# Will this change to a Trainium2 kernel pass its check?

The kernel runs 3 model parts in a row (aimv2, helium, llama1b) on the 8 cores of one Trainium2 chip. It is written with Tile and Bass and kept as a source tree under src/, which a build step joins into one file. The check builds it, runs it in the instruction-level simulator with the race detector on, and compares the outputs with a reference. The source before the change passes.

## The change

~~~diff
--- a/src/common/arena.py
+++ b/src/common/arena.py
@@ -20,12 +20,12 @@
     rows=(0, 1, 2, 3), q=4, k=5, v=6, table=7,
     scores=(0, 1, 2, 3), weights=(4, 7), mix=(5, 6), project=(7, 1, 2, 3),
     gate=(4, 4, 6, 4), up=(5, 5, 7, 5), hidden=(0, 1), down=((6, 7), (2, 3), (2, 3), (2, 3)),
-    fold=(2, 6, 2, 2), out=(2, 3, 0, 3),
+    fold=(2, 6, 2, 0), out=(2, 3, 0, 3),
 )
 HELIUM = SimpleNamespace(
     norm=(1, 0), raw=(6, 6, 4), swapped=(7, 7, 5), scores=((6, 7), (6, 7), (4, 5)), weights=(0, 1), project=(2, 6, 7),
 )
-LLAMA1B = SimpleNamespace(chain=3, qkv=2, past=2, values=2, keys=(4, 5))
+LLAMA1B = SimpleNamespace(chain=3, qkv=2, past=2, values=2, keys=(2, 3, 4, 5))
 class Arena:
     def __init__(self, nc, stack):
         self.nc = nc
--- a/src/helium/loads.py
+++ b/src/helium/loads.py
@@ -8,11 +8,13 @@
         src = k.ins[f"helium_w_{name}"][first : first + 1024, :].rearrange("(k p) c -> p k c", p=P)
         loads.append((w, w[:, :, c : c + n], src))
     return loads
-def load_angles(k, b, after):
+def load_angles(k, b):
     loads = [(raw, raw[:], k.ins[name][:, :].rearrange("(t p) c -> p t c", p=P)) for raw, name in ((b.cosn, "helium_cos"), (b.sinn, "helium_sin"))]
-    k.stream.load("load_angles", loads, after=after)
+    k.stream.load("load_angles", loads)
 def load_front(k, b, after):
-    k.stream.load("load_helium", rows(k, b, 0) + rows(k, b, 1), after=after)
+    low, high = rows(k, b, 0), rows(k, b, 1)
+    k.stream.load("load_helium", low[:1] + high, after=after)
+    k.stream.load("load_helium_kv", low[1:], queue="scalar", after=after)
 def load_back(k, b, after):
     src = k.ins["helium_w_o"][:, :].rearrange("(k p) c -> p k c", p=P)
     k.stream.load("load_helium_o", pieces(b.wo, b.wo[:], src, 8), after=after)
--- a/src/llama1b/cache.py
+++ b/src/llama1b/cache.py
@@ -19,5 +19,5 @@
     lane.over(bank, c.keysT)
 def steps(k, c):
     act, dve = (k.act, k.nc.scalar.copy), (k.dve, k.nc.vector.tensor_copy)
-    return [(turn, c, 2 * i, BANKS[i % 2], *(act, dve)[i % 2]) for i in range(4)]
+    return [(turn, c, 2 * i, BANKS[i], *(act, dve)[i % 2]) for i in range(4)]
 
--- a/src/llama1b/scores.py
+++ b/src/llama1b/scores.py
@@ -42,7 +42,7 @@
         nc.tensor.matmul(new[0:ROWS, 0:SEQS], c.spread[:, j * ROWS : (j + 1) * ROWS], c.knew[:], start=j == 0, stop=False)
     c.at["scored new"] = pe.add(nc.tensor.matmul(new[0:ROWS, 0:SEQS], ident[0:ROWS, 0:ROWS], k.consts.own_key[:], start=False, stop=True))
     pe.over(c.spread, c.knew, c.keysT, past, new)
-def weights(k, c):
+def exponents(k, c):
     nc, act, dve = k.nc, k.act, k.dve
     past, new = k.bank[PASTS], k.bank[NEW]
     dve.wait(c.at["scored"])
@@ -54,9 +54,11 @@
     act.wait(n)
     act.add(softmax.exponents(nc, c.weights[:, 0:PAST], past[0:ROWS, :], c.nmax[:, 2:3], c.rsum[:, 0:1]))
     n = act.add(softmax.exponents(nc, c.weights[:, PAST:], new[0:ROWS, 0:SEQS], c.nmax[:, 2:3], c.rsum[:, 1:2]))
-    k.give(n, PASTS, NEW)
+    c.at["powered"] = k.give(n, PASTS, NEW)
     act.over(past, new, c.nmax)
-    dve.wait(n)
+def divide(k, c):
+    nc, dve = k.nc, k.dve
+    dve.wait(c.at["powered"])
     n = dve.add(nc.vector.tensor_tensor(c.rsum[:, 2:3], c.rsum[:, 0:1], c.rsum[:, 1:2], ALU.add))
     dve.wait(n)
     c.at["weighed"] = softmax.divide(k, c.weights[:], c.rsum[:, 2:3], c.rinv[:])
--- a/src/schedule.py
+++ b/src/schedule.py
@@ -45,11 +45,11 @@
     return [
         (a_loads.load_entry, a),
         (consts.first,), CUT,
-        (a_loads.load_index,), (a_loads.load_mlp, a),
+        (a_loads.load_index,), (a_loads.load_mlp, a), (h_loads.load_angles, b),
         (warm, 7, 4), (turn, a, 0), (copy, a, 0, dve), (squares, a, 0), (warm, 7, 3), CUT,
         (gains.turn, 7, 1), CUT,
         (turn, a, 1), (copy, a, 1, dve), (squares, a, 1), (turn, a, 2), (copy, a, 2, dve), (squares, a, 2),
-        (turn, a, 3), (copy, a, 3, dve), (squares, a, 3), (warm, 7, 1), (a_norm.roots, a),
+        (turn, a, 3), (copy, a, 3, dve), (squares, a, 3), (warm, 7, 1), (a_norm.roots, a), (l_loads.load_cache, c, "k", [0], []),
         (a_loads.load_own, a),
         (consts.rest,), (h_weights.constants, b), CUT,
     ]
@@ -74,7 +74,7 @@
         (project, a, 1), (send_x1, a, 1), gain(dve, a.wg, range(3)), (mix, a, 0),
         (project, a, 2), (send_x1, a, 2), (send_mix, a, 0), gain(dve, a.wg, range(3, 8)), gain(act, a.wu, range(2)),
         (project, a, 3), (send_x1, a, 3), gain(dve, a.wu, range(4, 8)), gain(act, a.wu, range(2, 4)), (warm, 4, 6),
-        (sq, a, 1, dve), (h_loads.load_angles, b, [a.x1R[1]]), (h_loads.load_front, b, [a.x1R[1]]),
+        (sq, a, 1, dve), (h_loads.load_front, b, [a.x1R[1]]),
         (up, a, 1, 0), (sums, a, 1), (roots, a, 1), (up, a, 1, 1), (activate, a, 1),
         (up, a, 2, 0), (sq, a, 2, dve), (turn, a, 1), (h_weights.twice, b), (sums, a, 2), (roots, a, 2), (warm, 2, 1),
         (down, a, 1, dve, act), (send_down, a, 1),
@@ -91,26 +91,28 @@
     swap, values, table, rotate, own = h_qkv.swap, h_qkv.values, h_norm.table, h_qkv.rotate, h_project.own_columns
     mix = lambda t: [(h_att.mix, b, t, 0), (h_att.mix, b, t, 1), (h_att.send, b, t)]
     return [
-        (sq, a, b, 0, act), (h_loads.load_back, b, [a.zR[0]]), (l_loads.load_queries, c, [a.zR[0]]), (l_loads.load_cache, c, "k", [0], [a.zR[0]]),
+        (sq, a, b, 0, act), (h_loads.load_back, b, [a.zR[0]]), (l_loads.load_queries, c, [a.zR[0]]),
         (products, a, b, 0, 0), (sums, b, 0), (roots, b, 0), (products, a, b, 0, 1), (rounded, b, 0), (values, b, 0), (swap, b, 0), (table, b, 0),
         (turn, a, 3), (rotate, b, 0), (own, a, b, 0), (warm, 4, 3),
         (scores, b, 0, 0), (scores, b, 0, 1), (fold, a, 2), (send_z, a, 2), (warm, 4, 3), (divide, b, 0, 0), (weights, b, 0, 0, dve), (warm, 4, 1),
         (divide, b, 0, 1), (weights, b, 0, 1, dve), (warm, 4, 1), *mix(0),
-        (down, a, 3, dve, act), (send_down, a, 3), (a_up.squares, a, 0, act), (up, a, 0, 0), (a_up.sums, a, 0), (a_up.roots, a, 0), (a_fold.rows, a, 1),
+        (down, a, 3, dve, act), (send_down, a, 3), (a_up.squares, a, 0, act), (up, a, 0, 0), (a_fold.rows, a, 1),
         (sq, a, b, 1, dve), (products, a, b, 1, 0), (sums, b, 1), (roots, b, 1), (products, a, b, 1, 1), (rounded, b, 1), (values, b, 1),
+        (a_up.sums, a, 0), (a_up.roots, a, 0),
         (h_project.run, b, 0), (l_loads.load_front, c, [b.mixR[0]]), (l_loads.load_cache, c, "k", [1], [b.mixR[0]]),
-        (swap, b, 1), (l_enter.pick, b, c), (l_enter.send, c), (table, b, 1), (rotate, b, 1), (own, a, b, 1), (fold, a, 3), (send_z, a, 3),
-        (up, a, 0, 1), (a_up.activate, a, 0), keys[0], (scores, b, 1, 0), (scores, b, 1, 1), (a_fold.rows, a, 2), (a_fold.rows, a, 3),
-        (turn, a, 0), (divide, b, 1, 0), (divide, b, 1, 1), keys[1], (warm, 3, 2),
+        (swap, b, 1), (l_enter.pick, b, c), (l_enter.send, c), (table, b, 1), (rotate, b, 1), (own, a, b, 1),
+        (scores, b, 1, 0), (scores, b, 1, 1), keys[0], (fold, a, 3), (send_z, a, 3), keys[1], (up, a, 0, 1), (a_fold.rows, a, 2),
         (l_enter.gain, c), (l_loads.load_cache, c, "v", [0, 1], [c.xR]), (l_loads.load_back, c, [c.xR]),
-        (l_qkv.products, c, 0), (l_enter.sums, c), (l_enter.roots, c), (l_qkv.tables, c), (l_qkv.scale_tables, c), (l_qkv.products, c, 1),
-        (l_qkv.rotate, c), (weights, b, 1, 0, act), (weights, b, 1, 1, act), keys[2], keys[3], *mix(1), (outputs.send_first, a, b), (outputs.store_first, a, b),
-        (l_scores.spread, c), (warm, 2, 2), (l_scores.scores, c), (sq, a, b, 2, dve), (l_scores.weights, c),
-        (products, a, b, 2, 0), (sums, b, 2), (products, a, b, 2, 1), (rounded, b, 2), (l_mix.turn, c), (roots, b, 2), (values, b, 2), (swap, b, 2),
-        (l_mix.values, c), (table, b, 2), (rotate, b, 2), (own, a, b, 2), (warm, 6, 1), (l_mix.lift, c), (l_mix.send, c),
+        (divide, b, 1, 0), (divide, b, 1, 1), (l_qkv.products, c, 0), (l_enter.sums, c), (l_enter.roots, c), (a_up.activate, a, 0),
+        (l_qkv.tables, c), (l_qkv.scale_tables, c), (l_qkv.products, c, 1),
+        (l_qkv.rotate, c), (weights, b, 1, 0, act), (weights, b, 1, 1, act), keys[2], keys[3],
+        (l_scores.spread, c), *mix(1), (outputs.send_first, a, b), (turn, a, 0), (a_fold.rows, a, 3), (l_scores.scores, c), (sq, a, b, 2, dve),
+        (l_scores.exponents, c), (products, a, b, 2, 0), (sums, b, 2), (roots, b, 2), (products, a, b, 2, 1), (l_scores.divide, c), (rounded, b, 2),
+        (l_mix.turn, c), (table, b, 2), (swap, b, 2), (values, b, 2),
+        (l_mix.values, c), (rotate, b, 2), (own, a, b, 2), (warm, 6, 2), (l_mix.lift, c), (l_mix.send, c),
         (scores, b, 2, 0), (scores, b, 2, 1), (down, a, 0, dve, act), (send_down, a, 0), (divide, b, 2, 0), (divide, b, 2, 1),
-        (weights, b, 2, 0, dve), (weights, b, 2, 1, act), *mix(2), (l_project.run, b, c), (h_project.run, b, 1), (fold, a, 0), (a_fold.rows, a, 0),
-        (warm, 3, 6), (h_project.run, b, 2),
+        (weights, b, 2, 0, dve), (weights, b, 2, 1, act), *mix(2), (outputs.store_first, a, b), (l_project.run, b, c), (h_project.run, b, 1), (fold, a, 0),
+        (a_fold.rows, a, 0), (warm, 3, 2), (h_project.run, b, 2),
         (outputs.send_last, a, b, c), (outputs.store_last, a, b, c),
     ]
 
~~~

## Review

The change moves step order in the schedule. This look opens the schedule before the change: which steps stand in which order, and how are the lists joined and cut?

~~~text
$ cat -n src/schedule.py | sed -n '1,80p'
1	from contextlib import ExitStack
2	from src import outputs
3	from src.aimv2 import attention as a_att
4	from src.aimv2 import fold as a_fold
5	from src.aimv2 import loads as a_loads
6	from src.aimv2 import mlp_down as a_down
7	from src.aimv2 import mlp_up as a_up
8	from src.aimv2 import norm as a_norm
9	from src.aimv2 import plan as a_plan
10	from src.aimv2 import project as a_project
11	from src.aimv2 import qkv as a_qkv
12	from src.common import arena, consts, exchange, gains
13	from src.common.core import Core
14	from src.common.play import CUT, play
15	from src.common.warm import warm
16	from src.helium import attention as h_att
17	from src.helium import loads as h_loads
18	from src.helium import norm as h_norm
19	from src.helium import plan as h_plan
20	from src.helium import project as h_project
21	from src.helium import qkv as h_qkv
22	from src.helium import weights as h_weights
23	from src.llama1b import cache as l_cache
24	from src.llama1b import enter as l_enter
25	from src.llama1b import loads as l_loads
26	from src.llama1b import mix as l_mix
27	from src.llama1b import plan as l_plan
28	from src.llama1b import project as l_project
29	from src.llama1b import qkv as l_qkv
30	from src.llama1b import scores as l_scores
31	def run(tc, ins, outs):
32	    with ExitStack() as stack:
33	        k = Core(tc, ins, outs, stack)
34	        a = a_plan.Plan(k.arena)
35	        b = h_plan.Plan(k.arena, a.receive_end)
36	        c = l_plan.Plan(k.arena, b.work_end, b.receive_end)
37	        k.gains = gains.Gains(k.arena, k.consts.end, arena.CONSTS_END)
38	        with exchange.opened(tc, a.received + b.received + c.received, 32) as k.exchange, tc.manual_schedule():
39	            play(k, "enter", enter(k, a, b, c))
40	            play(k, "aimv2", aimv2(k, a, b, c))
41	            play(k, "helium", helium(k, a, b, c))
42	def enter(k, a, b, c):
43	    dve = k.dve
44	    turn, copy, squares = a_norm.turn, a_norm.copy, a_norm.squares
45	    return [
46	        (a_loads.load_entry, a),
47	        (consts.first,), CUT,
48	        (a_loads.load_index,), (a_loads.load_mlp, a),
49	        (warm, 7, 4), (turn, a, 0), (copy, a, 0, dve), (squares, a, 0), (warm, 7, 3), CUT,
50	        (gains.turn, 7, 1), CUT,
51	        (turn, a, 1), (copy, a, 1, dve), (squares, a, 1), (turn, a, 2), (copy, a, 2, dve), (squares, a, 2),
52	        (turn, a, 3), (copy, a, 3, dve), (squares, a, 3), (warm, 7, 1), (a_norm.roots, a),
53	        (a_loads.load_own, a),
54	        (consts.rest,), (h_weights.constants, b), CUT,
55	    ]
56	def aimv2(k, a, b, c):
57	    act, dve = k.act, k.dve
58	    scores, exponents, weights, copy, mix, send_mix = a_att.scores, a_att.exponents, a_att.weights, a_att.copy, a_att.mix, a_att.send
59	    project, send_x1 = a_project.run, a_project.send
60	    gain = lambda lane, w, tiles: (a_up.gains, a, lane, w, tiles)
61	    scale = lambda lane, half, tiles: (h_weights.scale, b, lane, half, tiles)
62	    sq, up, sums, roots = a_up.squares, a_up.products, a_up.sums, a_up.roots
63	    activate, turn, down, send_down = a_up.activate, a_up.turn, a_down.run, a_down.send
64	    queries, keys, values = a_qkv.copy_queries, a_qkv.copy_keys, a_qkv.copy_values
65	    return [
66	        (a_qkv.gains_qk, a), (a_qkv.gains_v, a), (a_norm.diagonals, a), (a_qkv.products_qk, a),
67	        (a_qkv.products_v, a, range(6)), (queries, a, 1, 1), (keys, a), (queries, a, 2, 2),
68	        (scores, a, 1), (a_qkv.products_v, a, (6, 7)), (scores, a, 2), (scores, a, 3), (exponents, a, 1), (values, a),
69	        (queries, a, 0, 1), (scores, a, 0), (exponents, a, 2),
70	        (warm, 4, 2), (weights, a, 1), (exponents, a, 3), (warm, 5, 2), (copy, a, 1, dve), (mix, a, 1), (send_mix, a, 1),
71	        (weights, a, 2), (warm, 6, 1), (copy, a, 2, act), (exponents, a, 0), (mix, a, 2), (send_mix, a, 2),
72	        (weights, a, 3), (warm, 5, 2), (copy, a, 3, dve), (mix, a, 3), (send_mix, a, 3),
73	        (gains.turn, 4, 2), (weights, a, 0), (warm, 6, 1), (copy, a, 0, act), (warm, 4, 3),
74	        (project, a, 1), (send_x1, a, 1), gain(dve, a.wg, range(3)), (mix, a, 0),
75	        (project, a, 2), (send_x1, a, 2), (send_mix, a, 0), gain(dve, a.wg, range(3, 8)), gain(act, a.wu, range(2)),
76	        (project, a, 3), (send_x1, a, 3), gain(dve, a.wu, range(4, 8)), gain(act, a.wu, range(2, 4)), (warm, 4, 6),
77	        (sq, a, 1, dve), (h_loads.load_angles, b, [a.x1R[1]]), (h_loads.load_front, b, [a.x1R[1]]),
78	        (up, a, 1, 0), (sums, a, 1), (roots, a, 1), (up, a, 1, 1), (activate, a, 1),
79	        (up, a, 2, 0), (sq, a, 2, dve), (turn, a, 1), (h_weights.twice, b), (sums, a, 2), (roots, a, 2), (warm, 2, 1),
80	        (down, a, 1, dve, act), (send_down, a, 1),
~~~

This look asks at which offsets the llama1b tiles are placed.

~~~text
$ cat -n src/llama1b/plan.py | sed -n '1,80p'
1	from src.common import arena
2	from src.common.places import Places, per
3	from src.common.types import BF16, CORES, F32, P
4	from src.llama1b.config import HEAD, HEADS, KT, OUT, PAIRS, PAST, QUARTERS, ROWS, SEQS, TILES
5	CACHE = {
6	    **per(2, "kc", [P, SEQS // 2, TILES, HEAD], BF16),
7	    "vc": ([P, SEQS, TILES, HEAD], BF16),
8	    "keysT": ([P, PAIRS, PAST], BF16),
9	}
10	FRONT_A = {"wq": ([P, KT, HEADS * HEAD], BF16)}
11	FRONT_B = {"wkv": ([P, CORES, 2, 2, HEAD], BF16)}
12	BACK = {"wo": ([P, KT, OUT], BF16)}
13	EARLY = {
14	    "cosn": ([SEQS, 32], BF16),
15	    "sinn": ([SEQS, 32], BF16),
16	    "xs": ([P, 2, SEQS], BF16),
17	    "ownT": ([SEQS, QUARTERS, P], BF16),
18	    "mixq": ([P, QUARTERS, HEAD], BF16),
19	}
20	FRONT = {
21	    "trig": ([SEQS, 2, 2, 32], F32),
22	    "trigr": ([SEQS, 2, 2, 32], F32),
23	    "turnA": ([SEQS, HEADS + 1, HEAD], F32),
24	    "turnB": ([SEQS, HEADS + 1, HEAD], F32),
25	    "turned": ([SEQS, HEADS + 1, HEAD], BF16),
26	    "spread": ([P, PAIRS * (ROWS + 8)], BF16),
27	    "knew": ([P, SEQS], BF16),
28	    "vnew": ([SEQS, HEAD], BF16),
29	}
30	TAIL = {
31	    "sq": ([P, KT, SEQS], BF16),
32	    "xg": ([P, KT, SEQS], BF16),
33	    "weights": ([ROWS, PAST + SEQS], BF16),
34	    "weightsT": ([P, TILES, ROWS], BF16),
35	    "mixs": ([P, 2, SEQS], BF16),
36	    "ys": ([SEQS, OUT], BF16),
37	    "mean": ([SEQS, 1], F32),
38	    "r": ([SEQS, 1], F32),
39	    "nmax": ([ROWS, 3], F32),
40	    "rsum": ([ROWS, 3], F32),
41	    "rinv": ([ROWS, 1], F32),
42	}
43	RECEIVE = {"xR": ([P, CORES, 2, SEQS], BF16), "mixR": ([P, CORES, 2, SEQS], BF16), "yN": ([SEQS, CORES, OUT], BF16)}
44	class Plan(Places):
45	    def __init__(self, arena_, work_at, receive_at):
46	        super().__init__(arena_, "l_")
47	        self.at = {}
48	        self.lay(CACHE, arena.ENTRY, arena.ENTRY_END)
49	        self.lay(FRONT_A, arena.TWIN2, arena.TWIN2_END)
50	        self.lay(FRONT_B, arena.WEIGHTS1, arena.WEIGHTS1 + 6 * arena.K)
51	        self.lay(BACK, arena.RECEIVE, arena.RECEIVE + 8 * arena.K)
52	        self.lay(EARLY, work_at, arena.WORK2_END)
53	        self.lay(FRONT, arena.HIDDEN1, arena.HIDDEN1_END)
54	        self.lay(TAIL, self.receive(RECEIVE, receive_at, arena.RECEIVE_END), arena.SLAB)
~~~

The aimv2 tiles must be placed too. Which aimv2 tiles lie where?

~~~text
$ cat -n src/aimv2/plan.py | sed -n '1,80p'
1	from src.aimv2.config import HIDDEN, KT, PARTS, STEP, TILES, TOKENS
2	from src.common import arena
3	from src.common.places import Places, per
4	from src.common.types import BF16, CORES, F32, P
5	ENTRY = {
6	    **per(TILES, "x", [P, KT * P], BF16),
7	    **per(2, "junk", [P, KT * P], BF16),
8	    "diag": ([P, 2, TILES, P], BF16),
9	    "table": ([P, TOKENS], F32),
10	}
11	TURNED = {"hT": ([P, KT, TOKENS], BF16)}
12	SQUARES = per(TILES, "sq", [P, KT, P], BF16)
13	WEIGHTS = {
14	    **per(PARTS, "w1", [P, 2, STEP, P], BF16),
15	    "w1v": ([P, KT, P], BF16),
16	    "wo": ([P, KT, P], BF16),
17	    "wg": ([P, KT, HIDDEN], BF16),
18	    "wu": ([P, KT, HIDDEN], BF16),
19	    "wd": ([P, 3, KT * P], BF16),
20	}
21	SOFTMAX = {**per(TILES, "P", [P, TOKENS], BF16), **per(TILES, "PT", [P, TILES, P], BF16)}
22	HEADS = {
23	    "qT": ([P, TOKENS], BF16),
24	    "kT": ([P, TOKENS], BF16),
25	    "v": ([P, TILES, P], BF16),
26	}
27	ROWS = {
28	    **per(2, "tanh", [P, HIDDEN], F32),
29	    **per(2, "gate", [P, HIDDEN], F32),
30	    **per(2, "hid", [P, HIDDEN], BF16),
31	}
32	WORK = {
33	    "xs": ([P, TILES, P], BF16),
34	    **per(TILES, "mixs", [P, P], BF16),
35	    **per(TILES, "x1f", [P, P], F32),
36	    **per(TILES, "x1s", [P, P], BF16),
37	    **per(TILES, "ys", [P, P], BF16),
38	    **per(TILES, "yn", [P, P], BF16),
39	    "ssq": ([P, TILES], F32),
40	    "r": ([P, TILES], F32),
41	    "high": ([P, TILES], BF16),
42	    "low": ([P, TILES], F32),
43	    **per(TILES, "nmax", [P, 1], F32),
44	    **per(TILES, "rsum", [P, 1], F32),
45	    **per(TILES, "rinv", [P, 1], F32),
46	    **per(TILES, "mean", [P, 1], F32),
47	    **per(TILES, "rh", [P, 1], F32),
48	    **per(TILES, "c", [P, 1], F32),
49	}
50	DOWN = {**per(TILES, "dns", [P, KT, P], BF16), **per(TILES, "hidT", [P, 3, P], BF16)}
51	RECEIVE = {
52	    **per(TILES, "mixR", [P, CORES, P], BF16),
53	    **per(TILES, "x1R", [P, CORES, P], BF16),
54	    **per(TILES, "dnR", [P, CORES, P], BF16),
55	    **per(TILES - 1, "zR", [P, CORES, P], BF16),
56	    **per(TILES, "yN", [P, CORES, P], BF16),
57	}
58	class Plan(Places):
59	    def __init__(self, arena_):
60	        super().__init__(arena_, "a_")
61	        self.at = {}
62	        self.lay(ENTRY, arena.ENTRY, arena.ENTRY_KEYS)
63	        self.lay(TURNED, arena.ENTRY_KEYS, arena.ENTRY_END)
64	        self.lay(SQUARES, arena.ENTRY_KEYS, arena.ENTRY_END)
65	        self.lay(WEIGHTS, arena.WEIGHTS1, arena.WEIGHTS1_END)
66	        self.lay(SOFTMAX, arena.SOFTMAX1, arena.HEADS1)
67	        self.lay(HEADS, arena.HEADS1, arena.HIDDEN1)
68	        self.lay(ROWS, arena.HIDDEN1, arena.HIDDEN1_END)
69	        self.lay(WORK, arena.HIDDEN1_END, arena.DOWN1)
70	        self.lay(DOWN, arena.DOWN1, arena.WORK1_END)
71	        self.receive_end = self.receive(RECEIVE, arena.RECEIVE, arena.RECEIVE_END)
~~~

How does play split a list at CUT, and in which sections do loads, sends and engine steps land?

~~~text
$ cat -n src/common/play.py | sed -n '1,60p'
1	CUT = "cut"
2	OUTSIDE = ("send", "store", "load")
3	def play(k, name, steps):
4	    inside, count = [], 0
5	    def flush():
6	        nonlocal count
7	        if inside:
8	            with k.section(f"{name}{count}"):
9	                for fn, *args in inside:
10	                    fn(k, *args)
11	            inside.clear()
12	            count += 1
13	    for step in steps:
14	        if step == CUT:
15	            flush()
16	        elif step[0].__name__.split("__")[-1].startswith(OUTSIDE):
17	            flush()
18	            step[0](k, *step[1:])
19	        else:
20	            inside.append(step)
21	    flush()
~~~

The rows of tiles 2 and 3 move. Which tiles do run, send and rows touch?

~~~text
$ cat -n src/aimv2/fold.py | sed -n '1,70p'
1	from src.common import matmul
2	from src.common.arena import AIMV2, wide
3	from src.common.types import ALU, CORES, P
4	def run(k, p, t):
5	    nc, number, bank = k.nc, AIMV2.fold[t], k.bank[AIMV2.fold[t]]
6	    out = bank[:, 0:P]
7	    k.take(k.pe, number)
8	    n = k.pe.add(matmul.accumulate(nc, out, [(k.consts.ident[:], p.dnR[t][:, r, :]) for r in range(CORES)]))
9	    k.pe.over(p.dnR[t])
10	    k.dve.wait(n)
11	    p.at["folded", t] = n = k.dve.add(nc.vector.tensor_tensor(p.ys[t][:], out, p.x1f[t][:], ALU.add))
12	    k.give(n, number)
13	    k.dve.over(bank, p.x1f[t], p.ys[t])
14	def send(k, p, t):
15	    k.exchange.gather(p.zR[t - 1][:], p.ys[t][:], "R p c -> S p R c")
16	def rows(k, p, t):
17	    nc, number, bank = k.nc, AIMV2.out[t], k.bank[AIMV2.out[t]]
18	    out = wide(bank)[:, 0:P]
19	    k.take(k.pe, number)
20	    k.pe.wait(p.at["folded", t])
21	    n = k.pe.add(nc.tensor.transpose(out, p.ys[t][:], k.consts.ident[:]))
22	    k.pe.over(p.ys[t])
23	    k.act.wait(n)
24	    k.give(k.act.add(nc.scalar.copy(p.yn[t][:], out)), number)
25	    k.act.over(bank, p.yn[t])
~~~

The steps sums, roots and activate of tile 0 move past helium steps of tile 1, and activate also past loads. Which banks and tiles do squares, products, sums, roots, activate and turn hold in between?

~~~text
$ cat -n src/aimv2/mlp_up.py | sed -n '1,80p'
1	from src.aimv2.config import EPS, GAIN_M, HID, HIDDEN, KT, STAT, turn_of
2	from src.common import matmul, norms
3	from src.common.arena import AIMV2, wide
4	from src.common.types import ACT, ALU, P
5	GATE, UP, TURN = AIMV2.gate, AIMV2.up, AIMV2.hidden
6	def gains(k, p, lane, w, tiles):
7	    for i in tiles:
8	        g = k.consts.gains1[:, GAIN_M + i : GAIN_M + i + 1]
9	        if lane is k.act:
10	            n = lane.add(k.nc.scalar.activation(w[:, i, :], w[:, i, :], ACT.Copy, scale=g))
11	        else:
12	            n = lane.add(lane.engine.tensor_scalar(w[:, i, :], w[:, i, :], g, None, ALU.mult))
13	        p.at["gained", id(w), i] = n
14	    lane.over(w)
15	def squares(k, p, t, lane):
16	    p.at["squared", t] = norms.square(k, lane, p.sq[t][:], p.x1R[t][:])
17	    lane.over(p.x1R[t], p.sq[t])
18	def products(k, p, t, part):
19	    nc, i = k.nc, turn_of(t) % 2
20	    gate, up = k.bank[GATE[t]], k.bank[UP[t]]
21	    if part == 0:
22	        k.take(k.pe, GATE[t], UP[t])
23	    for j in range(part * KT // 2, (part + 1) * KT // 2):
24	        one = dict(start=j == 0, stop=j == KT - 1)
25	        k.pe.wait(p.at.get(("gained", id(p.wg), j)), p.at.get(("gained", id(p.wu), j)))
26	        nc.tensor.matmul(gate[:, 0:HIDDEN], p.x1R[t][:, j, :], p.wg[:, j, :], **one)
27	        inst = nc.tensor.matmul(up[:, 0:HIDDEN], p.x1R[t][:, j, :], p.wu[:, j, :], **one)
28	    p.at["multiplied", t] = k.pe.add(inst)
29	    k.pe.over(p.x1R[t], p.wg, p.wu, gate, up)
30	def sums(k, p, t):
31	    p.at["summed", t] = norms.sums(k, TURN[turn_of(t) % 2], p.sq[t], STAT, p.at["squared", t])
32	def roots(k, p, t):
33	    n = norms.root(k, TURN[turn_of(t) % 2], p.mean[t], p.rh[t], 4 * EPS, p.at["summed", t])
34	    p.at["rooted", t] = n
35	    k.dve.wait(n)
36	    p.at["halved", t] = k.dve.add(k.nc.vector.scalar_tensor_tensor(p.c[t][:], p.rh[t][:], 2.0, p.rh[t][:], ALU.mult, ALU.mult))
37	    k.dve.over(p.rh[t], p.c[t])
38	def activate(k, p, t):
39	    nc, i = k.nc, turn_of(t) % 2
40	    gate, up = k.bank[GATE[t]], k.bank[UP[t]]
41	    k.take(k.act, ("tanh", i))
42	    k.act.wait(p.at["multiplied", t], p.at["rooted", t])
43	    n = k.act.add(nc.scalar.activation(p.tanh[i][:], gate[:, 0:HIDDEN], ACT.Tanh, scale=p.rh[t][:]))
44	    k.act.over(p.rh[t])
45	    k.take(k.dve, ("gate", i), ("hid", i))
46	    k.dve.wait(n)
47	    n = k.dve.add(nc.vector.scalar_tensor_tensor(p.gate[i][:], p.tanh[i][:], 1.0, gate[:, 0:HIDDEN], ALU.add, ALU.mult))
48	    k.give(n, GATE[t], ("tanh", i))
49	    k.dve.over(gate, p.tanh[i])
50	    k.dve.wait(n, p.at["halved", t])
51	    n = k.dve.add(nc.vector.scalar_tensor_tensor(p.hid[i][:], up[:, 0:HIDDEN], p.c[t][:], p.gate[i][:], ALU.mult, ALU.mult))
52	    p.at["hidden", t] = k.give(n, UP[t], ("gate", i))
53	    k.dve.over(up, p.gate[i], p.c[t], p.hid[i])
54	def turn(k, p, t):
55	    nc, i = k.nc, turn_of(t) % 2
56	    bank = k.bank[TURN[i]]
57	    out = wide(bank)[:, 0 : 3 * P].rearrange("p (j c) -> p j c", j=3)
58	    k.take(k.pe, TURN[i])
59	    k.pe.wait(p.at["hidden", t])
60	    n = k.pe.add(matmul.turn_blocks(nc, out, p.hid[i], k.consts.ident, HID))
61	    k.give(n, ("hid", i))
62	    k.pe.over(p.hid[i])
63	    k.act.wait(n)
64	    k.act.add(nc.scalar.copy(p.hidT[t][:, 0:2, :], out[:, 0:2, :]))
65	    p.at["turned", t] = k.give(k.act.add(nc.scalar.copy(p.hidT[t][0:96, 2, :], out[0:96, 2, :])), TURN[i])
66	    k.act.over(bank, p.hidT[t])
~~~

Hazard named: activate of tile 0 now shares one section with tables, scale_tables, rotate and spread, llama1b steps whose FRONT tiles lie on tanh and gate from HIDDEN1. turn of tile 0 now stands behind tables, scale_tables, rotate and spread, and activate of tile 0 just ahead of tables. Which engines write trig, trigr, turnA, turnB, turned and vnew, and after which waits?

~~~text
$ cat -n src/llama1b/qkv.py | sed -n '1,80p'
1	from src.common import matmul
2	from src.common.arena import LLAMA1B
3	from src.common.types import ACT, ALU
4	from src.llama1b.config import COLUMNS, HEAD, HEADS, KT, SEQS
5	BANK = LLAMA1B.qkv
6	N = HEADS + 1
7	def tables(k, c):
8	    g, pool = k.nc.gpsimd, k.pool
9	    for i, sign in enumerate((-1.0, 1.0)):
10	        pool.add(g.tensor_copy(c.trig[:, 0, i, :], c.cosn[:]))
11	        n = pool.add(g.tensor_scalar(c.trig[:, 1, i, :], c.sinn[:], sign, None, ALU.mult))
12	    c.at["trig"] = n
13	    pool.add(g.memset(c.ownT[:], 0.0))
14	    k.give(pool.add(g.memset(c.spread[:], 0.0)), "llama tables")
15	    pool.over(c.cosn, c.sinn, c.trig, c.spread, c.ownT)
16	def scale_tables(k, c):
17	    k.act.wait(c.at["rooted"], c.at["trig"])
18	    c.at["trigr"] = k.act.add(k.nc.scalar.activation(c.trigr[:], c.trig[:], ACT.Copy, scale=c.r[:]))
19	    k.act.over(c.r, c.trig, c.trigr)
20	def products(k, c, part):
21	    nc, bank, q = k.nc, k.bank[BANK][0:SEQS, :], HEADS * HEAD
22	    if part == 0:
23	        k.take(k.pe, BANK)
24	        k.pe.wait(c.at["gained"])
25	    for i in range(part * KT // 2, (part + 1) * KT // 2):
26	        nc.tensor.matmul(bank[:, 0:q], c.xg[:, i, :], c.wq[:, i, :], start=i == 0, stop=False)
27	        inst = nc.tensor.matmul(bank[:, q:COLUMNS], c.xg[:, i, :], c.wkv[:, i // 2, :, i % 2, :], start=False, stop=i == KT - 1)
28	    c.at["multiplied"] = k.pe.add(inst)
29	    k.pe.over(c.xg, c.wq, c.wkv, k.bank[BANK])
30	def rotate(k, c):
31	    nc, dve, bank = k.nc, k.dve, k.bank[BANK][0:SEQS, :]
32	    heads = bank[:, 0 : N * HEAD].rearrange("b (h s e) -> b h s e", h=N, s=2)
33	    cos = c.trigr[:, 0, :, :].unsqueeze(1).to_broadcast([SEQS, N, 2, 32])
34	    turnA, turnB = (x[:].rearrange("b h (s e) -> b h s e", s=2) for x in (c.turnA, c.turnB))
35	    dve.wait(c.at["multiplied"], c.at["trigr"])
36	    dve.add(nc.vector.tensor_tensor(turnA, heads, cos, ALU.mult))
37	    for s in range(2):
38	        sin = c.trigr[:, 1, s, :].unsqueeze(1).to_broadcast([SEQS, N, 32])
39	        n = dve.add(nc.vector.tensor_tensor(turnB[:, :, s, :], heads[:, :, 1 - s, :], sin, ALU.mult))
40	    dve.wait(n)
41	    c.at["rotated"] = dve.add(nc.vector.tensor_tensor(c.turned[:], c.turnA[:], c.turnB[:], ALU.add))
42	    n = dve.add(nc.vector.tensor_scalar(c.vnew[:], bank[:, N * HEAD : COLUMNS], c.r[:], None, ALU.mult))
43	    c.at["vnew"] = k.give(n, BANK)
44	    dve.over(k.bank[BANK], c.r, c.trigr, c.vnew, c.turnA, c.turnB, c.turned)
~~~

The aimv2 steps call norms.sums and norms.root with a bank number. Do they take and give that bank?

~~~text
$ cat -n src/common/norms.py | sed -n '1,70p'
1	from src.common import matmul
2	from src.common.types import ACT, ALU
3	def square_rows(nc, junk, ssq, x, width):
4	    return nc.scalar.activation(junk, x, ACT.Square, scale=width**-0.5, accum_out=ssq)
5	def square_rows_with_eps(nc, junk, mean, x, width, eps):
6	    return nc.vector.tensor_tensor_reduce(junk, x, x, 1.0 / width, eps, ALU.mult, ALU.add, mean)
7	def add_eps(engine, out, mean, eps):
8	    return engine.tensor_scalar(out, mean, eps, None, ALU.add)
9	def inverse_root(k, r, shifted):
10	    exponent = k.consts.exponent[0 : r.shape[0], 0 : r.shape[1]]
11	    return k.nc.gpsimd.tensor_tensor(r, shifted, exponent, ALU.pow)
12	def scale_rows(nc, engine, out, x, r):
13	    return engine.tensor_scalar(out, x, r, None, ALU.mult)
14	def square(k, lane, sq, x):
15	    if lane is k.act:
16	        return lane.add(k.nc.scalar.activation(sq, x, ACT.Square))
17	    return lane.add(k.nc.vector.tensor_tensor(sq, x, x, ALU.mult))
18	def sums(k, number, sq, stat, squared):
19	    bank, column, rows = k.bank[number], k.consts.stat[:, stat : stat + 1], sq.shape[2]
20	    k.take(k.pe, number)
21	    k.pe.wait(squared)
22	    n = k.pe.add(matmul.accumulate(k.nc, bank[0:rows, 0:1], [(sq[:, j, :], column) for j in range(sq.shape[1])]))
23	    k.pe.over(sq, bank)
24	    return n
25	def root(k, number, mean, r, eps, summed):
26	    bank, rows = k.bank[number], mean.shape[0]
27	    k.dve.wait(summed)
28	    n = k.give(k.dve.add(add_eps(k.nc.vector, mean[:], bank[0:rows, 0:1], eps)), number)
29	    k.dve.over(bank)
30	    k.pool.wait(n)
31	    n = k.pool.add(inverse_root(k, r[:], mean[:]))
32	    k.pool.over(mean, r)
33	    return n
~~~

The constants of llama1b are still open. Which numbers do the constants have?

~~~text
$ grep -rnE '^[A-Z_, ]+ = [^{]|take\(|give\(|wait_for\(|LLAMA1B|^def ' src/llama1b
src/llama1b/mix.py:1:from src.common.arena import LLAMA1B, wide
src/llama1b/mix.py:4:BANK, MIX = LLAMA1B.chain, LLAMA1B.values
src/llama1b/mix.py:5:def turn(k, c):
src/llama1b/mix.py:8:    k.take(pe, BANK)
src/llama1b/mix.py:17:    k.take(dve, "llama tables")
src/llama1b/mix.py:20:    c.at["weights turned"] = k.give(dve.add(nc.vector.tensor_copy(c.weightsT[:], past)), BANK)
src/llama1b/mix.py:22:def values(k, c):
src/llama1b/mix.py:26:    k.take(pe, MIX)
src/llama1b/mix.py:40:    c.at["mixed"] = k.give(act.add(nc.scalar.copy(c.mixq[:], src)), MIX)
src/llama1b/mix.py:42:def lift(k, c):
src/llama1b/mix.py:45:    k.take(pe, BANK)
src/llama1b/mix.py:55:    k.give(act.add(nc.scalar.copy(c.mixs[:], bank[:, 0 : 2 * SEQS].rearrange("p (h b) -> p h b", h=2))), BANK)
src/llama1b/mix.py:57:def send(k, c):
src/llama1b/config.py:1:SEQS, WIDTH, HEAD, HEADS, PAST = 16, 2048, 64, 4, 512
src/llama1b/config.py:2:KT = 16
src/llama1b/config.py:3:TILES = PAST // 128
src/llama1b/config.py:4:PAIRS = SEQS // 2
src/llama1b/config.py:5:QUARTERS = 4
src/llama1b/config.py:6:COLUMNS = (HEADS + 2) * HEAD
src/llama1b/config.py:7:ROWS = SEQS * HEADS
src/llama1b/config.py:8:OUT = 256
src/llama1b/config.py:9:EPS = 1e-06
src/llama1b/config.py:10:SCALE = 0.125
src/llama1b/config.py:11:GAIN = 16
src/llama1b/config.py:12:STAT = 2
src/llama1b/project.py:2:from src.common.arena import LLAMA1B
src/llama1b/project.py:4:BANK = LLAMA1B.chain
src/llama1b/project.py:5:def run(k, b, c):
src/llama1b/project.py:7:    k.take(k.pe, BANK)
src/llama1b/project.py:12:    k.give(k.act.add(nc.scalar.copy(c.ys[:], out)), BANK)
src/llama1b/enter.py:2:from src.common.arena import LLAMA1B
src/llama1b/enter.py:5:BANK = LLAMA1B.chain
src/llama1b/enter.py:6:def pick(k, b, c):
src/llama1b/enter.py:8:    k.take(k.pe, BANK)
src/llama1b/enter.py:16:    k.give(k.act.add(nc.scalar.copy(c.xs[:], bank[:, 0 : 2 * SEQS].rearrange("p (j c) -> p j c", j=2))), BANK)
src/llama1b/enter.py:18:def send(k, c):
src/llama1b/enter.py:20:def gain(k, c):
src/llama1b/enter.py:28:def sums(k, c):
src/llama1b/enter.py:30:def roots(k, c):
src/llama1b/cache.py:1:from src.common.arena import LLAMA1B, wide
(70 lines in all)
~~~

The lines show that tables clears spread and writes trig on the pool lane with no wait on activate, so tanh and gate bytes matter. outputs.send_first now also stands ahead of the rows step of tile 3. Which yn tiles does send_first read?

~~~text
$ cat -n src/outputs.py | sed -n '1,60p'
1	from src.common.types import P
2	def rows(a, t):
3	    return a.yN[t], lambda r: a.yN[t][:, r, :], a.yn[t][:]
4	def block(b, t):
5	    return b.yN[t], lambda r: b.yN[t][:, r, :], b.ys[t][:]
6	def y0(k, a, t):
7	    return k.outs[0][t * P : (t + 1) * P, :].rearrange("p (r c) -> p r c", c=P), a.yN[t][:]
8	def y1(k, b, t):
9	    return k.outs[1][t * P : (t + 1) * P, :], b.yN[t][:]
10	def send_first(k, a, b):
11	    k.exchange.collect([rows(a, 1), rows(a, 2), rows(a, 3), block(b, 0)])
12	def store_first(k, a, b):
13	    k.exchange.store([y0(k, a, 1), y0(k, a, 2), y0(k, a, 3), y1(k, b, 0)])
14	def send_last(k, a, b, c):
15	    k.exchange.gather(c.yN[:], c.ys[:], "R b c -> S b R c")
16	    k.exchange.collect([rows(a, 0), block(b, 1), block(b, 2)])
17	    k.exchange.close()
18	def store_last(k, a, b, c):
19	    sp = k.nc.sync
20	    early = a.mixR + a.x1R + a.dnR + a.zR + a.yN[1:] + b.mixR + b.yN[:1] + [c.xR, c.mixR, *c.kc, c.vc, c.wo, c.wq, c.wkv, b.wo]
21	    sp.keepalive_nop([sp.lower_ap(t[:]) for t in early])
22	    k.exchange.store([y0(k, a, 0), y1(k, b, 1), (k.outs[2][:, :], c.yN[:]), y1(k, b, 2)])
~~~

Whether tile 0 uses tanh and gate number 0 or 1 depends on turn_of in the aimv2 configuration. What does turn_of return for tile 0?

~~~text
$ cat -n src/aimv2/config.py | sed -n '1,30p'
1	TOKENS, WIDTH, HEAD, HIDDEN = 512, 1024, 128, 352
2	TILES = TOKENS // 128
3	ORDER = (1, 2, 3, 0)
4	KT = WIDTH // 128
5	PARTS, STEP = 2, 4
6	EPS = 1e-05
7	SCALE = 0.088388348
8	GAIN_M = 8
9	HID = ((0, 128), (128, 128), (256, 96))
10	STAT = 0
11	def turn_of(t):
12	    return ORDER.index(t)
~~~

The pool lane runs the tail of l_enter.roots ahead of tables. Does l_enter.sums or l_enter.roots make the pool wait for anything that follows the activate step of tile 0?

~~~text
$ cat -n src/llama1b/enter.py | sed -n '1,45p'
1	from src.common import norms
2	from src.common.arena import LLAMA1B
3	from src.common.types import ALU, CORES, P
4	from src.llama1b.config import EPS, GAIN, KT, SEQS, STAT
5	BANK = LLAMA1B.chain
6	def pick(k, b, c):
7	    nc, bank = k.nc, k.bank[BANK]
8	    k.take(k.pe, BANK)
9	    k.pe.wait(b.at["projected", 0])
10	    for j in range(2):
11	        columns = b.ys[0][:].rearrange("t (p j) -> t j p", j=2)[:, j, :]
12	        inst = nc.tensor.matmul(bank[:, j * SEQS : (j + 1) * SEQS], columns, k.consts.pick[:], start=True, stop=True)
13	    n = k.pe.add(inst)
14	    k.pe.over(b.ys[0])
15	    k.act.wait(n)
16	    k.give(k.act.add(nc.scalar.copy(c.xs[:], bank[:, 0 : 2 * SEQS].rearrange("p (j c) -> p j c", j=2))), BANK)
17	    k.act.over(bank, c.xs)
18	def send(k, c):
19	    k.exchange.gather(c.xR[:], c.xs[:], "R p j c -> S p R j c")
20	def gain(k, c):
21	    columns = k.consts.gains2[:, GAIN : GAIN + KT].rearrange("p (j r) -> p r j", j=2).unsqueeze(3).to_broadcast([P, CORES, 2, SEQS])
22	    out = c.xg[:].rearrange("p (r j) b -> p r j b", j=2)
23	    c.at["gained"] = k.dve.add(k.nc.vector.tensor_tensor(out, c.xR[:], columns, ALU.mult))
24	    k.dve.over(c.xg)
25	    x = c.xR[:].rearrange("p r j c -> p (r j) c")
26	    c.at["squared"] = k.dve.add(k.nc.vector.tensor_tensor(c.sq[:], x, x, ALU.mult))
27	    k.dve.over(c.xR, c.sq)
28	def sums(k, c):
29	    c.at["summed"] = norms.sums(k, BANK, c.sq, STAT, c.at["squared"])
30	def roots(k, c):
31	    c.at["rooted"] = norms.root(k, BANK, c.mean, c.r, EPS, c.at["summed"])
~~~

send_first reads yn of tiles 1, 2 and 3; turn_of(0) is 3, so tile 0 uses tanh and gate number 1; l_enter.roots adds no wait for activate. Left open: the collect code. Does the check report the gate and spread overlap first?

## Verdict

1. Before, activate of tile 0 ran in a section ahead of load_back. Now activate, tables and rotate share the section from load_back to the send in mix(1).
2. From HIDDEN1, aimv2 places tanh 2 x 1408, then gate 2 x 1408: gate 1 lies at 4224 to 5632. turn_of(0) % 2 = 1 selects it. FRONT places 512 + 512 + 1280 + 1280 + 640 = 4224 bytes, then spread, 8 x 72 x 2 = 1152: 4224 to 5376.
3. activate writes and reads gate 1 on DVE. tables clears spread on the pool; the pool's wait, in norms.root, is for an earlier DVE add. No read line orders the two: a data race.
4. send_first collects yn of tile 3, but rows of tile 3 now follows it: likely a bad read, later than step 3, because mix(1) follows rotate and spread.
5. The race weighs most.

Forecast: data race.

## The check

~~~text
tile_stack_aimv2_helium_llama1b.py: 45 modules, 1639 lines
E   concourse.bass_interp.WorkerRaceCondition: Worker process crashed during simulation: 2 (exit code 1), 3 (exit code 1), 4 (exit code 1), 7 (exit code 1), 8 (exit code 1)
E   Worker 2 raised bass_rust.RaceCondition: Single-core race (core 1)
E   WRITE(timed_kernel/l_spread_311) without proper synchronization with prior op WRITE(timed_kernel/a_gate1_141) which is DVE instruction #144, but this WRITE is only synchronized with DVE instructions through #143.
E   Prior Instruction I-1809 : DVE TensorScalarPtr wait:S[pe]>=108 out=[dt.float32@timed_kernel/a_gate1_141_set:[[352, 128], [1, 352]]] in=[dt.float32@timed_kernel/a_tanh1_139_set:[[352, 128], [1, 352]], 1, dt.float32@bank4_set:[[512, 128], [1, 352]]] op0=AluOpType.add reverse0=False op1=AluOpType.mult reverse1=False apply_transpose=False is_tensor_scalar_addr=False is_scalar_tensor_tensor=True is_tensor_tensor_scan=False negate_second_output=False  update:S[dve]++1 layer=timed_kernel
E   Current Instruction I-1817 :  PL Memset out=[dt.bfloat16@timed_kernel/l_spread_311_set:[[576, 128], [1, 576]]] mode=Const constant=0  update:S[pool]++1 layer=timed_kernel
E   Prior WRITE AP: PhysicalAccessPattern(ap=[[352, 128], [1, 352]], offset=0, dtype=dt.float32, dynamic_ap_info=None, memref='timed_kernel/a_gate1_141', memsetref='timed_kernel/a_gate1_141_set', shape_register=None, bass_ap=None)
E   Current WRITE AP: PhysicalAccessPattern(ap=[[576, 128], [1, 576]], offset=0, dtype=dt.bfloat16, dynamic_ap_info=None, memref='timed_kernel/l_spread_311', memsetref='timed_kernel/l_spread_311_set', shape_register=None, bass_ap=None)
E   Shadow view of prior WRITE:540
E   Shadow view of current WRITE:995
E   Prior Instruction Traceback:
E     File "test_sim_stack_aimv2_helium_llama1b.py", line 1161, in test_tile_stack_aimv2_helium_llama1b
E       _rtest()
E     File "test_sim_stack_aimv2_helium_llama1b.py", line 867, in test_tile_stack_aimv2_helium_llama1b
E       _ret = tile_stack_aimv2_helium_llama1b_kernel(tc, ins, outs)
E     File "src/main.py:14, in tile_stack_aimv2_helium_llama1b_kernel
E       schedule__run(tc, ins, outs)
E     File "src/schedule.py:41, in schedule__run
E       common_play__play(k, "helium", schedule__helium(k, a, b, c))
E     File "src/common/play.py:17, in common_play__play
E       flush()
E     File "src/common/play.py:10, in flush
E       fn(k, *args)
E     File "src/aimv2/mlp_up.py:47, in aimv2_mlp_up__activate
E       n = k.dve.add(nc.vector.scalar_tensor_tensor(p.gate[i][:], p.tanh[i][:], 1.0, gate[:, 0:aimv2_config__HIDDEN], common_types__ALU.add, common_types__ALU.mult))
E   Current Instruction Traceback:
E     File "test_sim_stack_aimv2_helium_llama1b.py", line 1161, in test_tile_stack_aimv2_helium_llama1b
E       _rtest()
E     File "test_sim_stack_aimv2_helium_llama1b.py", line 867, in test_tile_stack_aimv2_helium_llama1b
E       _ret = tile_stack_aimv2_helium_llama1b_kernel(tc, ins, outs)
E     File "src/main.py:14, in tile_stack_aimv2_helium_llama1b_kernel
E       schedule__run(tc, ins, outs)
E     File "src/schedule.py:41, in schedule__run
E       common_play__play(k, "helium", schedule__helium(k, a, b, c))
E     File "src/common/play.py:17, in common_play__play
E       flush()
E     File "src/common/play.py:10, in flush
E       fn(k, *args)
E     File "src/llama1b/qkv.py:14, in llama1b_qkv__tables
E       k.give(pool.add(g.memset(c.spread[:], 0.0)), "llama tables")
E   caused by RuntimeError: in instruction I-1817: OpDebugInfo(OpDebugInfoData { op_name: None, tensorizer_id: None, filename: Some("tile_stack_aimv2_helium_llama1b.py"), lineno: Some(1410), bass_funcname: Some("llama1b_qkv__tables"), kernel_name: Some("test_tile_stack_aimv2_helium_llama1b:timed_kernel"), 
E   (The other workers' errors are in this exception's `raised`, and on stderr.)
1 failed
~~~

## Finding the cause

The check named gate1 and spread, written by activate on DVE and tables on the pool, as forecast. Open is step 4 of the verdict, the yn read of tile 3 ahead of its rows step. Where are collect and gather defined, and where is collect used in src?

~~~text
$ grep -rnE 'collect|def gather|def store|yn\b|\.yN' src
src/aimv2/plan.py:38:    **per(TILES, "yn", [P, P], BF16),
src/aimv2/fold.py:24:    k.give(k.act.add(nc.scalar.copy(p.yn[t][:], out)), number)
src/aimv2/fold.py:25:    k.act.over(bank, p.yn[t])
src/outputs.py:3:    return a.yN[t], lambda r: a.yN[t][:, r, :], a.yn[t][:]
src/outputs.py:5:    return b.yN[t], lambda r: b.yN[t][:, r, :], b.ys[t][:]
src/outputs.py:7:    return k.outs[0][t * P : (t + 1) * P, :].rearrange("p (r c) -> p r c", c=P), a.yN[t][:]
src/outputs.py:9:    return k.outs[1][t * P : (t + 1) * P, :], b.yN[t][:]
src/outputs.py:11:    k.exchange.collect([rows(a, 1), rows(a, 2), rows(a, 3), block(b, 0)])
src/outputs.py:12:def store_first(k, a, b):
src/outputs.py:15:    k.exchange.gather(c.yN[:], c.ys[:], "R b c -> S b R c")
src/outputs.py:16:    k.exchange.collect([rows(a, 0), block(b, 1), block(b, 2)])
src/outputs.py:18:def store_last(k, a, b, c):
src/outputs.py:20:    early = a.mixR + a.x1R + a.dnR + a.zR + a.yN[1:] + b.mixR + b.yN[:1] + [c.xR, c.mixR, *c.kc, c.vc, c.wo, c.wq, c.wkv, b.wo]
src/outputs.py:22:    k.exchange.store([y0(k, a, 0), y1(k, b, 1), (k.outs[2][:, :], c.yN[:]), y1(k, b, 2)])
src/common/exchange.py:21:    def gather(self, received, sent, pattern):
src/common/exchange.py:26:        self.cc.wait_inc(self.sent, self.count, acquire_for_writing=self.sources, block_collective=True)
src/common/exchange.py:31:    def collect(self, moves):
src/common/exchange.py:40:    def store(self, pairs):
src/common/exchange.py:47:    with tc.collective(replica_groups=EVERYONE, shared_outs=[b[:] for b in buffers], sems=count) as handle:
~~~

Does the exchange start the transfers of a collect at the step itself, or does it hold them for a later step?

~~~text
$ cat -n src/common/exchange.py | sed -n '1,80p'
1	from contextlib import contextmanager
2	from concourse import mybir
3	from concourse.libnrt import ArmIdentity
4	from concourse.replica_groups import get_dma_mask_from_physical
5	from src.common.types import CORES, EVERYONE
6	NODE = 128
7	class Exchange:
8	    def __init__(self, tc, handle):
9	        self.tc, self.cc = tc, handle
10	        self.free = list(handle.sems)
11	        self.sent, self.count, self.sources = self.free.pop(0), 0, []
12	        self.where = {arm.logical: arm.pa for arm in (ArmIdentity(i, n=NODE) for i in range(NODE))}
13	        masks = [get_dma_mask_from_physical(self.where[r].phys, self.where[0].phys) for r in range(CORES)]
14	        self.arrivals = sum(bin(mask).count("1") for mask in masks)
15	    def broadcast(self, received, sent, **pattern):
16	        sem = self.free.pop(0)
17	        inc = self.cc.remote_dma_broadcast_einops(received, sent, remote_sem=sem, local_sem=self.sent, **pattern)
18	        self.count += self.tc.nc.gpsimd.remote_dma_broadcast_local_sem_inc
19	        self.sources.append(sent)
20	        self.cc.wait_inc(sem, inc, acquire=[received])
21	    def gather(self, received, sent, pattern):
22	        self.broadcast(received, sent, repeat=pattern)
23	    def scatter(self, received, sent, pattern):
24	        self.broadcast(received, sent, rearrange=pattern)
25	    def close(self):
26	        self.cc.wait_inc(self.sent, self.count, acquire_for_writing=self.sources, block_collective=True)
27	    def arms(self, engine):
28	        for arm in self.tc.SwitchCoreId([engine], n=NODE):
29	            rank = arm.logical % CORES
30	            yield arm, rank, self.where[arm.logical - rank]
31	    def collect(self, moves):
32	        sems = [self.free.pop(0) for _ in moves]
33	        for arm, rank, root in self.arms(mybir.EngineType.Pool):
34	            mask = get_dma_mask_from_physical(arm.pa.phys, root.phys)
35	            for sem, (_, slot, sent) in zip(sems, moves):
36	                self.cc.remote_dma(slot(rank), sent, remote_sem=sem, pid=root.pnc, routing_id=root.rid, dma_engine_mask=mask)
37	            if rank == 0:
38	                for sem, (buffer, _, _) in zip(sems, moves):
39	                    self.cc.wait_inc(sem, self.arrivals, acquire=[buffer[:]])
40	    def store(self, pairs):
41	        for _, rank, _ in self.arms(mybir.EngineType.SP):
42	            if rank == 0:
43	                for dst, src in pairs:
44	                    self.tc.nc.sync.dma_start(dst, src)
45	@contextmanager
46	def opened(tc, buffers, count):
47	    with tc.collective(replica_groups=EVERYONE, shared_outs=[b[:] for b in buffers], sems=count) as handle:
48	        yield Exchange(tc, handle)
~~~

Marks work inside one section. Which banks and tiles do exponents, divide, turn, copy and mix of the shared attention file hold and list?

~~~text
$ cat -n src/common/attention.py | sed -n '1,60p'
1	from src.common import matmul, softmax
2	from src.common.arena import wide
3	from src.common.types import ALU, P
4	def exponents(k, number, keys, nmax, weights, total, scored, scale=None):
5	    nc, bank = k.nc, k.bank[number]
6	    k.dve.wait(scored)
7	    n = k.dve.add(softmax.negated_max(nc, nmax[:], bank[:, 0:keys]))
8	    factor, shift = 1.0, nmax
9	    if scale:
10	        factors, ready, shift = scale
11	        k.dve.wait(n, ready)
12	        n = k.dve.add(nc.vector.tensor_scalar(shift[:], nmax[:], factors[:], None, ALU.mult))
13	        k.dve.over(nmax, factors)
14	        factor = factors[:]
15	    k.act.wait(n)
16	    n = k.act.add(softmax.exponents(nc, weights[:, 0:keys], bank[:, 0:keys], shift[:], total[:], factor))
17	    k.act.over(bank, shift, weights, total)
18	    return k.give(n, number)
19	def turned(bank, keys):
20	    return wide(bank)[:, 0:keys].rearrange("p (j c) -> p j c", c=P)
21	def divide(k, keys, weights, total, inverse, powered):
22	    k.dve.wait(powered)
23	    n = softmax.divide(k, weights[:, 0:keys], total[:], inverse[:])
24	    k.dve.over(weights, total, inverse)
25	    return n
26	def turn(k, number, keys, weights, divided):
27	    bank = k.bank[number]
28	    k.take(k.pe, number)
29	    k.pe.wait(divided)
30	    n = k.pe.add(matmul.turn_blocks(k.nc, turned(bank, keys), weights, k.consts.ident, matmul.even_blocks(keys // P)))
31	    k.pe.over(weights, bank)
32	    return n
33	def copy(k, number, keys, out, ready, lane):
34	    bank = k.bank[number]
35	    lane.wait(ready)
36	    src, dst = turned(bank, keys), out[:, 0 : keys // P, :]
37	    inst = k.nc.scalar.copy(dst, src) if lane is k.act else k.nc.vector.tensor_copy(dst, src)
38	    n = k.give(lane.add(inst), number)
39	    lane.over(bank, out)
40	    return n
41	def mix(k, number, keys, values, weights, *ready):
42	    k.take(k.pe, number)
43	    k.pe.wait(*ready)
44	    pairs = [(values[:, j, :], weights[:, j, :]) for j in range(keys // P)]
45	    n = k.pe.add(matmul.accumulate(k.nc, k.bank[number][:, 0:P], pairs))
46	    k.pe.over(weights, values, k.bank[number])
47	    return n
~~~

The mix file of llama1b also reads tiles that follow the moved steps, and it takes the llama tables name. Which tiles and engines do turn, values and lift use?

~~~text
$ cat -n src/llama1b/mix.py | sed -n '1,60p'
1	from src.common.arena import LLAMA1B, wide
2	from src.common.types import P
3	from src.llama1b.config import HEAD, HEADS, PAST, QUARTERS, ROWS, SEQS, TILES
4	BANK, MIX = LLAMA1B.chain, LLAMA1B.values
5	def turn(k, c):
6	    nc, pe, dve = k.nc, k.pe, k.dve
7	    bank, ident = k.bank[BANK], k.consts.ident
8	    k.take(pe, BANK)
9	    pe.wait(c.at["weighed"])
10	    past = wide(bank)[:, 0 : TILES * ROWS].rearrange("p (t c) -> p t c", t=TILES)
11	    own = wide(bank)[0:SEQS, TILES * ROWS : (TILES + 1) * ROWS]
12	    for t in range(TILES):
13	        nc.tensor.transpose(past[:, t, :], c.weights[:, t * P : (t + 1) * P], ident[0:ROWS, 0:ROWS])
14	    n = pe.add(nc.tensor.transpose(own, c.weights[:, PAST:], ident[0:ROWS, 0:ROWS]))
15	    pe.over(c.weights)
16	    dve.wait(n)
17	    k.take(dve, "llama tables")
18	    blocks = c.ownT[:].rearrange("b g (q x) -> b g q x", q=4)[:, :, :, 0:HEADS]
19	    dve.add(nc.vector.tensor_copy(blocks, own.rearrange("b (g q h) -> b g q h", g=QUARTERS, q=4)))
20	    c.at["weights turned"] = k.give(dve.add(nc.vector.tensor_copy(c.weightsT[:], past)), BANK)
21	    dve.over(bank, c.ownT, c.weightsT)
22	def values(k, c):
23	    nc, pe, act = k.nc, k.pe, k.act
24	    mix = k.bank[MIX]
25	    block = lambda g: slice(g * HEAD, (g + 1) * HEAD)
26	    k.take(pe, MIX)
27	    pe.wait(c.at["weights turned"], c.at["vnew"])
28	    for g in range(QUARTERS):
29	        nc.tensor.matmul(mix[:, block(g)], c.ownT[:, g, :], c.vnew[:], start=g == 0, stop=False)
30	    for b in range(SEQS):
31	        g, q = divmod(b, 4)
32	        for t in range(TILES):
33	            weights = c.weightsT[:, t, b * HEADS : (b + 1) * HEADS]
34	            last = g == QUARTERS - 1 and t == TILES - 1
35	            inst = nc.tensor.matmul(mix[32 * q : 32 * q + HEADS, block(g)], weights, c.vc[:, b, t, :], start=False, stop=last)
36	    n = pe.add(inst)
37	    pe.over(c.vnew, c.ownT, c.weightsT, c.vc)
38	    act.wait(n)
39	    src = mix[:, 0 : QUARTERS * HEAD].rearrange("p (g e) -> p g e", g=QUARTERS)
40	    c.at["mixed"] = k.give(act.add(nc.scalar.copy(c.mixq[:], src)), MIX)
41	    act.over(mix, c.mixq)
42	def lift(k, c):
43	    nc, pe, act = k.nc, k.pe, k.act
44	    bank = k.bank[BANK]
45	    k.take(pe, BANK)
46	    pe.wait(c.at["mixed"])
47	    out = bank[:, 0 : 2 * SEQS].rearrange("p (i g q) -> p i g q", i=2, g=QUARTERS)
48	    for s in range(2):
49	        for g in range(QUARTERS):
50	            dst = out[s * HEAD : (s + 1) * HEAD, :, g, :]
51	            inst = nc.tensor.matmul(dst, c.mixq[:, g, :], k.consts.select[:, s, :, :], start=g == 0, stop=g == QUARTERS - 1)
52	    n = pe.add(inst)
53	    pe.over(c.mixq)
54	    act.wait(n)
55	    k.give(act.add(nc.scalar.copy(c.mixs[:], bank[:, 0 : 2 * SEQS].rearrange("p (h b) -> p h b", h=2))), BANK)
56	    act.over(bank, c.mixs)
57	def send(k, c):
58	    k.exchange.gather(c.mixR[:], c.mixs[:], "R p h b -> S p R h b")
~~~

Exchange.collect starts its transfers at the step itself, so send_first would read yn of tile 3 before rows writes it; the attention and mix files show no further lost wait. Open stay the helium project banks and the rows of own. Does the kernel pass when the pool waits for gate 1 ahead of the spread clear and rows of tile 3 stands ahead of send_first?

The message names the spread clear on the pool (src/llama1b/qkv.py line 14) against the gate1 write on DVE (src/aimv2/mlp_up.py line 47). Both tiles start at HIDDEN1 + 4224. The change moved activate of tile 0 behind load_back, right ahead of tables, so one section holds both, and no printed line makes the clear wait for that write. The pool knows DVE through the add of norms.root, instruction 143, while gate1 is written by 144. The fix lets the pool wait for the last read of gate 1, the mark that activate gives. The same reordering put rows of tile 3 behind send_first, whose collect reads yn of tile 3 at once; the run ended before that, so the second edit is for a likely next failure.

~~~diff
--- a/src/llama1b/qkv.py
+++ b/src/llama1b/qkv.py
@@ -11,6 +11,7 @@
         n = pool.add(g.tensor_scalar(c.trig[:, 1, i, :], c.sinn[:], sign, None, ALU.mult))
     c.at["trig"] = n
     pool.add(g.memset(c.ownT[:], 0.0))
+    k.wait_for(pool, ("gate", 1))
     k.give(pool.add(g.memset(c.spread[:], 0.0)), "llama tables")
     pool.over(c.cosn, c.sinn, c.trig, c.spread, c.ownT)
 def scale_tables(k, c):
--- a/src/schedule.py
+++ b/src/schedule.py
@@ -106,7 +106,7 @@
         (divide, b, 1, 0), (divide, b, 1, 1), (l_qkv.products, c, 0), (l_enter.sums, c), (l_enter.roots, c), (a_up.activate, a, 0),
         (l_qkv.tables, c), (l_qkv.scale_tables, c), (l_qkv.products, c, 1),
         (l_qkv.rotate, c), (weights, b, 1, 0, act), (weights, b, 1, 1, act), keys[2], keys[3],
-        (l_scores.spread, c), *mix(1), (outputs.send_first, a, b), (turn, a, 0), (a_fold.rows, a, 3), (l_scores.scores, c), (sq, a, b, 2, dve),
+        (l_scores.spread, c), *mix(1), (a_fold.rows, a, 3), (outputs.send_first, a, b), (turn, a, 0), (l_scores.scores, c), (sq, a, b, 2, dve),
         (l_scores.exponents, c), (products, a, b, 2, 0), (sums, b, 2), (roots, b, 2), (products, a, b, 2, 1), (l_scores.divide, c), (rounded, b, 2),
         (l_mix.turn, c), (table, b, 2), (swap, b, 2), (values, b, 2),
         (l_mix.values, c), (rotate, b, 2), (own, a, b, 2), (warm, 6, 2), (l_mix.lift, c), (l_mix.send, c),
~~~

The kernel likely passes. The pool clears spread after the DVE mark that ends the use of gate 1, and send_first finds yn of tile 3 written. The remaining risk lies in the bank use of files that were not read and in the early loads, which would show as another message.

~~~text
tile_stack_aimv2_helium_llama1b.py: 45 modules, 1640 lines
Relative error of output 0 in the simulator: 3.684e-03
Relative error of output 1 in the simulator: 6.046e-03
Relative error of output 2 in the simulator: 7.651e-03
1 passed
~~~

The fix was run again with one part left out at a time (lines of the changed kernel):
- src/llama1b/qkv.py:14: needed; without it: E   concourse.bass_interp.WorkerRaceCondition: Worker process crashed during simulation: 2 (exit code 1), 3 (exit code 1), 4 (exit code 1), 5 (exit code 1), 6 (exit code 1), 7 (exit code 1)
- src/schedule.py:109: needed; without it: E   concourse.bass_interp.WorkerFailure: Worker process crashed during simulation: 1 (exit code 1), 2 (exit code 1), 3 (exit code 1), 4 (exit code 1), 5 (exit code 1), 6 (exit code 1), 7 (exit code 1)

## Why

The change moved activate of tile 0 in src/schedule.py behind l_loads.load_back, into the section that holds tables. There the pool clears spread (src/llama1b/qkv.py) and DVE writes gate 1 (src/aimv2/mlp_up.py); both tiles start at HIDDEN1 + 4224. The check reported a RaceCondition: the clear was synchronized with DVE through instruction 143, the gate write being 144. With only the pool's wait left out of the fix, a WorkerRaceCondition came again.

The change also placed rows of tile 3 behind send_first, which collects its yn. Without that repair the run ended in a WorkerFailure; its details were not printed, so its kind is not isolated.

Here activate of tile 0 and the spread clear passed in separate sections, or in one section with the pool's wait, and raced in one section without it.

Read before the verdict: src/schedule.py:1-80, src/llama1b/plan.py:1-80, src/aimv2/plan.py:1-80, src/common/play.py:1-60, src/aimv2/fold.py:1-70, src/aimv2/mlp_up.py:1-80, src/llama1b/qkv.py:1-80, src/common/norms.py:1-70, src/outputs.py:1-60, src/aimv2/config.py:1-30, src/llama1b/enter.py:1-45.
